# Will this change to a Trainium2 kernel pass its check?

The kernel runs 3 model parts in a row (vitl, musicgen, llama1b) on the 8 cores of one Trainium2 chip. It is written with Tile and Bass and kept as a source tree under src/, which a build step joins into one file. The check builds it, runs it in the instruction-level simulator with the race detector on, and compares the outputs with a reference. The source before the change passes.

## The change

~~~diff
--- a/src/common/arena.py
+++ b/src/common/arena.py
@@ -31,7 +31,7 @@
 _work, _top = _ends(_w, WORK)
 PLAN |= _work
 PLAN["vitl_entry"] = PLAN["llama_down"]
-PLAN["vitl_rows"] = (PLAN["vitl_wq"][0], PLAN["vitl_wo"][1])
+PLAN["vitl_rows"] = (PLAN["llama_down"][0] + 6 * KB, PLAN["llama_down"][0] + 14 * KB)
 PLAN["mg_rows"] = (PLAN["mg_wq"][0], PLAN["mg_wo"][1])
 PLAN["llama_hid"] = (PLAN["vitl_up"][0], PLAN["vitl_down"][1])
 assert BASE + _top <= END, BASE + _top - END
--- a/src/common/consts.py
+++ b/src/common/consts.py
@@ -20,10 +20,11 @@
     nc = k.nc
     g, v = nc.gpsimd, nc.vector
     with k.section("consts") as s:
+        s.dve(v.memset(c.zero[:], 0.0))
+        s.ends(s.dve, c.zero)
         s.pool(g.memset(c.ident[:], 1.0))
         s.pool(g.memset(c.mask[:], 0.0))
         s.pool(g.memset(c.power[:], -0.5))
-        s.dve(v.memset(c.zero[:], 0.0))
         s.pool(g.memset(c.ones[:], 1.0))
         s.pool(g.memset(c.dummy[:], 0.0))
         n = s.pool(g.memset(c.odd[:], 0.0))
@@ -44,7 +45,7 @@
             n = s.dve(v.tensor_copy(out=c.odd[:, t, 48 * t : 48 * t + 48], in_=c.ident[0:TILE, 1:TILE:2]))
         v.wait_ge(s.dve.sem, n)
         s.dve(v.tensor_scalar(out=c.odd8[:], in0=c.odd[:], scalar1=0.125, scalar2=None, op0=A.mult))
-        s.rest(*c.all())
+        s.rest(*(t for t in c.all() if t is not c.zero))
 def preload(k, func):
     with k.section("table") as s:
         s.act(k.nc.scalar.activation(out=k.consts.dummy[:, 1:2], in_=k.consts.dummy[:, 0:1], func=func))
--- a/src/common/fold.py
+++ b/src/common/fold.py
@@ -19,8 +19,8 @@
             if more is None:
                 s.dve(nc.vector.tensor_copy(out=out[:], in_=src))
             else:
-                s.dve(nc.vector.tensor_tensor(out=out[:], in0=src, in1=vec[more], op=A.add))
-                s.rest(vec.wide)
+                s.dve(nc.vector.tensor_tensor(out=out[:], in0=src, in1=more, op=A.add))
+                s.rest(*k.tensors_of(more))
             s.ends(s.dve, out)
         s.rest(bank)
 def scale(k, name, weights, vec, gain):
--- a/src/common/vectors.py
+++ b/src/common/vectors.py
@@ -22,6 +22,30 @@
         return self.raw[:, self.at[name]]
 def over_channels(src):
     return src.rearrange("(p j) -> p j", j=8)
-def one_each(src):
-    return src.rearrange("(p o) -> p o", o=1)
+class Columns:
+    def __init__(self, k, layer, spec):
+        self.k, self.layer, self.spec = k, layer, spec
+        width = sum(src.shape[1] for _, src in spec)
+        self.row = k.arena.place("vitl_entry", f"{layer}_row", [1, width], BF16)
+        self.wide = k.arena.place("const", f"{layer}_columns", [128, width // 128], F32)
+        self.at, n = {}, 0
+        for name, src in spec:
+            self.at[name] = slice(n, n + src.shape[1])
+            n += src.shape[1]
+    def load(self, engine):
+        for name, src in self.spec:
+            engine.dma_start(out=self.row[:, self.at[name]], in_=src)
+    def spread(self, bank):
+        k, nc = self.k, self.k.nc
+        n = self.wide.shape[1]
+        with k.section(f"{self.layer}_columns") as s:
+            for i in range(n):
+                ins = nc.tensor.matmul(k.banks[bank][:, i : i + 1], lhsT=self.row[:, 128 * i : 128 * i + 128], rhs=k.consts.ones[:, 0:1], start=True, stop=True)
+            p = s.pe(ins)
+            nc.vector.wait_ge(s.pe.sem, p)
+            s.dve(nc.vector.tensor_copy(out=self.wide[:], in_=k.banks[bank][:, 0:n]))
+            s.rest(self.row, self.wide, k.consts.ones, k.banks[bank])
+    def __getitem__(self, name):
+        at = self.at[name]
+        return self.wide[:, at.start // 128 : at.stop // 128]
 
--- a/src/schedule.py
+++ b/src/schedule.py
@@ -48,9 +48,9 @@
     fold.products(k, "vitl_fold", [vitl_mlp.products(v)], 3)
     v.vec.widen()
     fold.biases(k, "vitl_fold_out", [vitl_mlp.products(v)], 3)
+    vitl_mlp.prepare(k, v)
     vitl_own.after_attention(k, v, 0)
     x.normed(first)
-    vitl_mlp.prepare(k, v)
     fold.products(k, "mg_fold", mg_prepare.products(m), 2)
     m.vec.widen()
     fold.biases(k, "mg_fold_out", mg_prepare.products(m), 2)
@@ -128,8 +128,9 @@
     for q in (0, 1):
         k.nc.sync.dma_start(out=outs[2][:, 1024 * q : 1024 * q + 1024], in_=l.all[:, q, :])
 def enter(k, v, m, l, llama):
+    vitl_enter.load(k, v)
     v.first.load(k.nc.scalar)
-    vitl_enter.load(k, v)
+    v.cols.load(k.nc.scalar)
     consts.build(k)
     k.stream.pump(v.loads(), "vitl_load")
     v.vec.load(k.nc.scalar)
@@ -141,6 +142,7 @@
     l.vec.load(k.nc.gpsimd)
     v.first.widen()
     vitl_enter.flip(k, v)
+    v.cols.spread(7)
     vitl_enter.heads(k, v, 0)
     vitl_enter.heads(k, v, 1)
 
--- a/src/vitl/attn.py
+++ b/src/vitl/attn.py
@@ -8,6 +8,6 @@
 def mix(k, p, h):
     w = k.half[h]
     with k.section(f"vitl_mix{h}") as s:
-        mix_half(k, s, w, lambda t: [(k.half[c // 2].v[:, c % 2, :], 96) for c in range(4)], p.wo, p.first["bv"])
-        s.rest(*w.probs, *k.flipT, *(k.half[i].v for i in (0, 1)), w.mixT, p.wo, p.first.wide, k.consts.ident, *k.banks.half(h))
+        mix_half(k, s, w, lambda t: [(k.half[c // 2].v[:, c % 2, :], 96) for c in range(4)], p.wo, p.cols["bv"])
+        s.rest(*w.probs, *k.flipT, *(k.half[i].v for i in (0, 1)), w.mixT, p.wo, p.cols.wide, k.consts.ident, *k.banks.half(h))
 
--- a/src/vitl/enter.py
+++ b/src/vitl/enter.py
@@ -4,7 +4,7 @@
 from src.common.warm import warm
 from src.common.project import q_and_k, values
 from src.vitl.config import EPS
-WARM = (10, 4, 4)
+WARM = (9, 3, 3)
 DVE_TILES = 5
 def load(k, p):
     for c in range(3):
@@ -52,7 +52,7 @@
     w = k.half[h]
     with k.section(f"vitl_heads{h}") as s:
         hT = lambda j: p.hT[:, j, 192 * h : 192 * h + 192]
-        q_and_k(k, s, w, hT, p.wq, p.wk, p.first["bq"], p.first["bk"])
+        q_and_k(k, s, w, hT, p.wq, p.wk, p.cols["bq"], p.cols["bk"])
         values(k, s, w, hT, p.wv)
-        s.rest(w.qT, w.kT, w.v, p.hT, p.wq, p.wk, p.wv, p.first.wide, k.banks.of(h, 0, 1), k.banks.of(h, 1, 1))
+        s.rest(w.qT, w.kT, w.v, p.hT, p.wq, p.wk, p.wv, p.cols.wide, k.banks.of(h, 0, 1), k.banks.of(h, 1, 1))
 
--- a/src/vitl/mlp.py
+++ b/src/vitl/mlp.py
@@ -5,7 +5,7 @@
 from src.vitl.config import GATE
 WARM = (8, 0)
 def products(p):
-    return [p.up], p.vec, "b_m", p.bup, "bup"
+    return [p.up], p.vec, "b_m", p.bup, p.cols["bup"]
 def prepare(k, p):
     with k.section("vitl_gate_bias") as s:
         s.dve(k.nc.vector.tensor_scalar(out=p.bgate[:], in0=p.bup[:], scalar1=GATE, scalar2=None, op0=A.mult))
--- a/src/vitl/plan.py
+++ b/src/vitl/plan.py
@@ -1,6 +1,6 @@
 from src.common.norm import Moments
 from src.common.ops import BF16, F32, OWN
-from src.common.vectors import Vectors, one_each, over_channels
+from src.common.vectors import Columns, Vectors, over_channels
 class Plan:
     def __init__(self, k):
         a, ins = k.arena, k.ins
@@ -17,9 +17,10 @@
         self.bo, self.bdown = entry("vitl_bo", [1, 1024]), entry("vitl_bdown", [1, 1024])
         self.gate = [a.place("flipT", f"vitl_gate{t}", [128, 192], F32, at=1536 * t) for t in (0, 1)]
         self.moments = [Moments(k, "vitl_entry", f"mx{c}") for c in range(3)]
-        c, e = over_channels, one_each
-        self.first = Vectors(k, "vitl", [("g_a", c(i["g_a"][:])), ("b_a", c(i["b_a"][:])), ("bq", e(i["b_q"][:])), ("bk", e(i["b_k"][:])), ("bv", e(i["b_v"][:]))])
-        self.vec = Vectors(k, "vitl_m", [("g_m", c(i["g_m"][:])), ("b_m", c(i["b_m"][:])), ("bup", i["b_up"][:].rearrange("(m p) -> p m", p=128))])
+        c = over_channels
+        self.first = Vectors(k, "vitl", [("g_a", c(i["g_a"][:])), ("b_a", c(i["b_a"][:]))])
+        self.vec = Vectors(k, "vitl_m", [("g_m", c(i["g_m"][:])), ("b_m", c(i["b_m"][:]))])
+        self.cols = Columns(k, "vitl", [(n, i[b][:].unsqueeze(0)) for n, b in (("bq", "b_q"), ("bk", "b_k"), ("bv", "b_v"), ("bup", "b_up"))])
         self.bup = a.place("const", "vitl_up_bias", [128, 4], F32)
         self.bgate = a.place("const", "vitl_gate_bias", [128, 4], F32)
     def loads(self):
~~~

## Review

The change moves vitl_rows, adds a Columns class with its row in vitl_entry and its wide tile in const, and loads bias rows by DMA. Where do the arena's regions lie, and how does src/common/arena.py place tiles within them?

~~~text
$ cat -n src/common/arena.py | sed -n '1,80p'
1	from src.common.ops import BF16, F32
2	SIZE = {BF16: 2, F32: 4}
3	BASE, END = 16512, 229344
4	KB = 1024
5	WEIGHTS = {
6	    "vitl_wq": 2 * KB, "vitl_wk": 2 * KB, "vitl_wv": 2 * KB, "vitl_wo": 2 * KB,
7	    "vitl_up": 8 * KB, "vitl_down": 8 * KB,
8	    "mg_wq": 2 * KB, "mg_wk": 2 * KB, "mg_wv": 2 * KB, "mg_wo": 2 * KB,
9	    "mg_cq": 2 * KB, "mg_ck": 1536, "mg_cv": 1536, "mg_co": 2 * KB,
10	    "mg_up": 8 * KB, "mg_down": 8 * KB,
11	    "llama_gate": 32 * KB, "llama_up": 32 * KB, "llama_down": 32 * KB,
12	}
13	WORK = {
14	    "norm": 4 * 2 * KB,
15	    "hT": 2 * 3 * KB,
16	    "send": 4 * 2 * KB,
17	    "recv": 4 * 2 * KB,
18	    "probs": 4 * 1536,
19	    "flipT": 2 * 1536,
20	    "heads": 3840,
21	    "own": 4 * 2 * KB,
22	    "const": 4 * KB,
23	}
24	def _ends(start, sizes):
25	    out = {}
26	    for name, size in sizes.items():
27	        out[name] = (start, start + size)
28	        start += size
29	    return out, start
30	PLAN, _w = _ends(0, WEIGHTS)
31	_work, _top = _ends(_w, WORK)
32	PLAN |= _work
33	PLAN["vitl_entry"] = PLAN["llama_down"]
34	PLAN["vitl_rows"] = (PLAN["vitl_wq"][0], PLAN["vitl_wo"][1])
35	PLAN["mg_rows"] = (PLAN["mg_wq"][0], PLAN["mg_wo"][1])
36	PLAN["llama_hid"] = (PLAN["vitl_up"][0], PLAN["vitl_down"][1])
37	assert BASE + _top <= END, BASE + _top - END
38	class Arena:
39	    def __init__(self, nc):
40	        self.nc, self.used = nc, {}
41	    def place(self, region, name, shape, dtype, at=None):
42	        lo, hi = PLAN[region]
43	        size = SIZE[dtype]
44	        for n in shape[1:]:
45	            size *= n
46	        if at is None:
47	            at = self.used.get(region, 0)
48	            self.used[region] = at + (size + 31) // 32 * 32
49	        assert lo + at + size <= hi, (region, name, at, size, hi - lo)
50	        return self.nc.alloc_sbuf_tensor_at(name, list(shape), dtype, offset=BASE + lo + at)
~~~

The lines show vitl_entry is the whole 32 KB llama_down range and vitl_rows moves from the vitl_wq to vitl_wo range into llama_down plus 6 KB to plus 14 KB, inside vitl_entry; place checks only a region's end. Which tiles does src/vitl/plan.py put in vitl_entry, with what sizes?

~~~text
$ cat -n src/vitl/plan.py | sed -n '1,60p'
1	from src.common.norm import Moments
2	from src.common.ops import BF16, F32, OWN
3	from src.common.vectors import Vectors, one_each, over_channels
4	class Plan:
5	    def __init__(self, k):
6	        a, ins = k.arena, k.ins
7	        i = self.ins = {n.removeprefix("vitl_"): ins[n] for n in ins if n.startswith("vitl_")}
8	        self.wq, self.wk, self.wv = (a.place(f"vitl_{n}", f"vitl_{n}", [128, 8, 128], BF16) for n in ("wq", "wk", "wv"))
9	        self.wo = a.place("vitl_wo", "vitl_wo", [128, 1024], BF16)
10	        self.up = a.place("vitl_up", "vitl_up", [128, 8, 512], BF16)
11	        self.down = a.place("vitl_down", "vitl_down", [128, 4, 1024], BF16)
12	        entry = lambda name, shape, dtype=BF16: a.place("vitl_entry", name, shape, dtype)
13	        self.x = [entry(f"x{c}", [128, 1024]) for c in range(3)]
14	        self.n = [entry(f"xn{c}", [128, 1024]) for c in range(3)]
15	        self.hT = entry("xT", [128, 8, 384])
16	        self.xown = [entry(f"xown{h}", [OWN, 1024]) for h in (0, 1)]
17	        self.bo, self.bdown = entry("vitl_bo", [1, 1024]), entry("vitl_bdown", [1, 1024])
18	        self.gate = [a.place("flipT", f"vitl_gate{t}", [128, 192], F32, at=1536 * t) for t in (0, 1)]
19	        self.moments = [Moments(k, "vitl_entry", f"mx{c}") for c in range(3)]
20	        c, e = over_channels, one_each
21	        self.first = Vectors(k, "vitl", [("g_a", c(i["g_a"][:])), ("b_a", c(i["b_a"][:])), ("bq", e(i["b_q"][:])), ("bk", e(i["b_k"][:])), ("bv", e(i["b_v"][:]))])
22	        self.vec = Vectors(k, "vitl_m", [("g_m", c(i["g_m"][:])), ("b_m", c(i["b_m"][:])), ("bup", i["b_up"][:].rearrange("(m p) -> p m", p=128))])
23	        self.bup = a.place("const", "vitl_up_bias", [128, 4], F32)
24	        self.bgate = a.place("const", "vitl_gate_bias", [128, 4], F32)
25	    def loads(self):
26	        i = self.ins
27	        t = lambda n: i[n][:, :].rearrange("(p j) e -> p j e", j=8)
28	        return [(self.wk, t("w_k")), (self.wq, t("w_q")), (self.wv, t("w_v")), (self.wo, i["w_o"][:, :]), (self.up, t("w_up")),
29	                (self.bo, i["b_o"][:].unsqueeze(0)), (self.down, i["w_down"][:, :].rearrange("(m p) e -> p m e", p=128)),
30	                (self.bdown, i["b_down"][:].unsqueeze(0))]
~~~

By plan.py lines 13-15, x takes 0-6 KB of vitl_entry, xn 6-12 KB and xT 12-18 KB, so vitl_rows now covers xn and 2 KB of xT. Which places in src/common use the region?

~~~text
$ grep -rnE '_rows"|\.place\(|_rows'"'"'|PLAN\[' src/common
src/common/norm.py:4:        self.raw = k.arena.place(region, f"{name}_raw", [128, 2, 6], F32)
src/common/norm.py:5:        self.mv = k.arena.place(region, f"{name}_mv", [128, 2], F32)
src/common/norm.py:6:        self.rs = k.arena.place(region, f"{name}_rs", [128, 2], F32)
src/common/arena.py:33:PLAN["vitl_entry"] = PLAN["llama_down"]
src/common/arena.py:34:PLAN["vitl_rows"] = (PLAN["vitl_wq"][0], PLAN["vitl_wo"][1])
src/common/arena.py:35:PLAN["mg_rows"] = (PLAN["mg_wq"][0], PLAN["mg_wo"][1])
src/common/arena.py:36:PLAN["llama_hid"] = (PLAN["vitl_up"][0], PLAN["vitl_down"][1])
src/common/arena.py:42:        lo, hi = PLAN[region]
src/common/work.py:8:        self.rows = place("vitl_rows", f"vitl_rows{h}", [TILE, 2, 1024], BF16)
src/common/work.py:9:        self.rows1 = place("mg_rows", f"mg_rows{h}", [TILE, 2, 1024], BF16)
src/common/consts.py:5:        place = lambda name, shape, dtype=BF16: k.arena.place("const", name, shape, dtype)
src/common/vectors.py:6:        self.raw = k.arena.place("const", f"{layer}_raw", [128, width], BF16)
src/common/vectors.py:7:        self.wide = k.arena.place("const", f"{layer}_wide", [128, width], F32)
~~~

work.py line 8 puts rows in vitl_rows; line 9 puts rows1 in mg_rows. In what order does src/schedule.py emit the sections, and where do the loads stand?

~~~text
$ cat -n src/schedule.py | sed -n '1,80p'
1	import concourse.bass as bass
2	from concourse import mybir
3	from src.common import consts, fold
4	from src.common.core import Core
5	from src.common.exchange import Exchange
6	from src.common.ops import BF16, F
7	from src.common.stream import Stream
8	from src.common.work import Half
9	from src.llama1b import down as llama_down
10	from src.llama1b import gate as llama_gate
11	from src.llama1b import rows as llama_rows
12	from src.llama1b.plan import Plan as LlamaPlan
13	from src.musicgen import attn as mg_attn
14	from src.musicgen import cross as mg_cross
15	from src.musicgen import mlp as mg_mlp
16	from src.musicgen import own as mg_own
17	from src.musicgen import prepare as mg_prepare
18	from src.musicgen.plan import Plan as MgPlan
19	from src.vitl import attn as vitl_attn
20	from src.vitl import enter as vitl_enter
21	from src.vitl import mlp as vitl_mlp
22	from src.vitl import own as vitl_own
23	from src.vitl.plan import Plan as VitlPlan
24	E = mybir.EngineType
25	def store(k, out, h, rows):
26	    for t in (0, 1):
27	        at = 96 * (2 * h + t)
28	        k.nc.sync.dma_start(out=out[at : at + 96, :], in_=rows[:, t, :])
29	def run(tc, ins, outs):
30	    k = Core(tc, ins, outs)
31	    k.ds = bass.ds
32	    k.stream = Stream(k)
33	    k.half = [Half(k, h) for h in (0, 1)]
34	    k.flipT = [k.arena.place("flipT", f"flipT{t}", [128, 768], BF16) for t in (0, 1)]
35	    v, m, l = VitlPlan(k), MgPlan(k), LlamaPlan(k)
36	    k.x = Exchange(k, [t for w in k.half for t in (*w.recv, w.norm, w.rows, w.rows1)])
37	    with tc.manual_schedule(engines={E.Activation, E.DVE, E.Pool, E.SP}):
38	        stages(k, v, m, l, outs)
39	    k.x.close()
40	def stages(k, v, m, l, outs):
41	    first, second = k.half
42	    x, llama = k.x, l.loads()
43	    enter(k, v, m, l, llama)
44	    vitl_attn.rows(k, v, 0)
45	    vitl_attn.mix(k, v, 0)
46	    x.scatter_half(first)
47	    vitl_attn.rows(k, v, 1)
48	    fold.products(k, "vitl_fold", [vitl_mlp.products(v)], 3)
49	    v.vec.widen()
50	    fold.biases(k, "vitl_fold_out", [vitl_mlp.products(v)], 3)
51	    vitl_own.after_attention(k, v, 0)
52	    x.normed(first)
53	    vitl_mlp.prepare(k, v)
54	    fold.products(k, "mg_fold", mg_prepare.products(m), 2)
55	    m.vec.widen()
56	    fold.biases(k, "mg_fold_out", mg_prepare.products(m), 2)
57	    vitl_attn.mix(k, v, 1)
58	    x.scatter_half(second)
59	    consts.preload(k, F.Sigmoid)
60	    k.stream.pump(llama[0:3], "llama_load0", behind=[first.norm])
61	    vitl_mlp.up(k, v, 0)
62	    vitl_own.after_attention(k, v, 1)
63	    x.normed(second)
64	    vitl_mlp.down(k, v, 0)
65	    x.scatter_half(first)
66	    vitl_own.result(k, v, 0)
67	    x.normed(first)
68	    x.result(first, first.rows, 6)
69	    mg_prepare.heads(k, m)
70	    vitl_mlp.up(k, v, 1)
71	    consts.preload(k, F.Exp)
72	    k.stream.pump(llama[3:6], "llama_load3", behind=[first.norm])
73	    mg_attn.rows(k, m, 0)
74	    vitl_mlp.down(k, v, 1)
75	    x.scatter_half(second)
76	    mg_attn.mix(k, m, 0)
77	    x.scatter_half(first)
78	    vitl_own.result(k, v, 1)
79	    x.normed(second)
80	    x.result(second, second.rows, 6)
~~~

The first 80 lines give part of the main order. In what order does the rest of src/schedule.py put the pumps and stores?

~~~text
$ cat -n src/schedule.py | sed -n '80,150p'
80	    x.result(second, second.rows, 6)
81	    mg_own.after_attention(k, m, 0)
82	    x.normed(first)
83	    mg_prepare.source(k, m)
84	    mg_prepare.later(k, m)
85	    mg_attn.rows(k, m, 1)
86	    k.stream.pump(llama[6:9], "llama_load6", behind=[first.norm])
87	    mg_cross.rows(k, m, 0)
88	    mg_attn.mix(k, m, 1)
89	    x.scatter_half(second)
90	    mg_cross.mix(k, m, 0)
91	    x.scatter_half(first)
92	    mg_own.after_attention(k, m, 1)
93	    x.normed(second)
94	    store(k, outs[0], 0, first.rows)
95	    mg_own.after_cross(k, m, 0)
96	    x.normed(first)
97	    mg_cross.rows(k, m, 1)
98	    k.stream.pump(llama[9:12], "llama_load9", behind=[first.norm])
99	    store(k, outs[0], 1, second.rows)
100	    mg_mlp.up(k, m, 0)
101	    mg_cross.mix(k, m, 1)
102	    x.scatter_half(second)
103	    mg_mlp.down(k, m, 0)
104	    x.scatter_half(first)
105	    mg_own.after_cross(k, m, 1)
106	    x.normed(second)
107	    l.vec.widen()
108	    mg_own.result(k, m, 0)
109	    x.result(first, first.rows1, 4)
110	    mg_mlp.up(k, m, 1)
111	    consts.preload(k, F.Silu)
112	    llama_rows.flip(k, l)
113	    mg_mlp.down(k, m, 1)
114	    x.scatter_half(second)
115	    llama_rows.pick(k, l)
116	    store(k, outs[1], 0, first.rows1)
117	    llama_rows.scale(k, l)
118	    llama_gate.gate(k, l)
119	    mg_own.result(k, m, 1)
120	    x.result(second, second.rows1, 4)
121	    store(k, outs[1], 1, second.rows1)
122	    for q in (0, 1):
123	        llama_down.down(k, l, q)
124	        x.scatter(q, l.send[q], l.recv[q])
125	    for q in (0, 1):
126	        llama_down.own(k, l, q)
127	        x.gather(6 + q, l.y[q][:], l.all[:, q, :])
128	    for q in (0, 1):
129	        k.nc.sync.dma_start(out=outs[2][:, 1024 * q : 1024 * q + 1024], in_=l.all[:, q, :])
130	def enter(k, v, m, l, llama):
131	    v.first.load(k.nc.scalar)
132	    vitl_enter.load(k, v)
133	    consts.build(k)
134	    k.stream.pump(v.loads(), "vitl_load")
135	    v.vec.load(k.nc.scalar)
136	    k.stream.pump(m.loads(), "mg_load")
137	    consts.preload(k, F.Exp)
138	    vitl_enter.norm(k, v)
139	    vitl_enter.load_own(k, v)
140	    m.vec.load(k.nc.gpsimd)
141	    l.vec.load(k.nc.gpsimd)
142	    v.first.widen()
143	    vitl_enter.flip(k, v)
144	    vitl_enter.heads(k, v, 0)
145	    vitl_enter.heads(k, v, 1)
~~~

The sections name tensors through ends and rest, and the change calls k.tensors_of. How do Section.ends, Section.rest and Core.tensors_of in core.py order accesses?

~~~text
$ cat -n src/common/core.py | sed -n '1,70p'
1	from concourse import mybir
2	from src.common.arena import Arena
3	from src.common.banks import Banks
4	ENGINES = ("pe", "act", "dve", "pool", "sp")
5	SETS = 8
6	class Count:
7	    def __init__(self, sem):
8	        self.sem, self.n = sem, 0
9	    def __call__(self, ins, by=1):
10	        ins.then_inc(self.sem, by)
11	        self.n += by
12	        return self.n
13	class Section:
14	    def __init__(self, core, name):
15	        self.core, self.name, self.done, self.others = core, name, {}, []
16	        turn = core.turn % SETS
17	        core.turn += 1
18	        self.pe, self.act, self.dve, self.pool, self.sp = (Count(s) for s in core.sets[turn])
19	    def __enter__(self):
20	        self.guard = self.core.tc.tile_critical(name=self.name, done=self.done)
21	        self.guard.__enter__()
22	        return self
23	    def ends(self, count, *tensors):
24	        self.done.setdefault((count.sem, count.n), []).extend(t[:] for t in tensors)
25	    def rest(self, *tensors):
26	        self.others += [t[:] for t in tensors]
27	    def __exit__(self, *exc):
28	        for count in (self.pe, self.act, self.dve, self.pool, self.sp):
29	            if count.n:
30	                self.done.setdefault((count.sem, count.n), []).extend(self.others)
31	        return self.guard.__exit__(*exc)
32	class Core:
33	    def __init__(self, tc, ins, outs):
34	        self.tc, self.nc, self.ins, self.outs = tc, tc.nc, ins, outs
35	        self.arena, self.banks = Arena(tc.nc), Banks(tc.nc)
36	        self.sets = [[tc.alloc_semaphore(f"s{i}_{e}") for e in ENGINES] for i in range(SETS)]
37	        self.turn = 0
38	    def section(self, name):
39	        return Section(self, name)
40	    def tensors_of(self, *views, but=()):
41	        found = {v.tensor.name: v.tensor for v in (x[:] for x in views)}
42	        for t in but:
43	            found.pop(t[:].tensor.name, None)
44	        return list(found.values())
~~~

The rows tiles move onto xn and xT, and later onto llama_down weights, so the load order decides. In what order does src/llama1b/plan.py give its loads and which tiles does it place where?

~~~text
$ cat -n src/llama1b/plan.py | sed -n '1,60p'
1	from src.common.ops import BF16, F32
2	from src.common.vectors import Vectors, over_channels
3	from src.llama1b.config import ROWS
4	class Plan:
5	    def __init__(self, k):
6	        a, ins = k.arena, k.ins
7	        self.ins = {n.removeprefix("llama1b_"): ins[n] for n in ins if n.startswith("llama1b_")}
8	        pieces = lambda n, shape: [a.place(f"llama_{n}", f"llama_{n}{i}", shape, BF16, at=8192 * i) for i in range(4)]
9	        self.gate, self.up, self.down = pieces("gate", [128, 4, 1024]), pieces("up", [128, 4, 1024]), pieces("down", [128, 2, 2048])
10	        hid = lambda name, shape, dtype=BF16: a.place("llama_hid", f"l_{name}", shape, dtype)
11	        self.hT = hid("hT", [128, 16, ROWS])
12	        self.hid = hid("hid", [ROWS, 1024])
13	        self.hidT = hid("hidT", [128, 8, ROWS])
14	        self.act = hid("act", [ROWS, 1024], F32)
15	        self.picked = hid("picked", [ROWS, 1024])
16	        self.y = [a.place("probs", f"l_y{q}", [12, 1024], BF16, at=0) if q == 0 else hid("y1", [12, 1024]) for q in (0, 1)]
17	        self.scale = a.place("const", "l_scale", [ROWS, 4], F32)
18	        w = k.half[0]
19	        self.rows, self.send, self.recv, self.all = w.rows1, w.send, w.recv, w.norm
20	        g = self.ins["g_m"]
21	        self.vec = Vectors(k, "llama", [("g0", over_channels(g[0:1024])), ("g1", over_channels(g[1024:2048]))])
22	    def wide(self, name):
23	        w = self.ins[name]
24	        for half in (0, 1):
25	            rows = w[1024 * half : 1024 * half + 1024, :].rearrange("(p j) e -> p j e", j=8)
26	            for q in (0, 4):
27	                yield rows[:, q : q + 4, :]
28	    def loads(self):
29	        rows = self.ins["w_down"][:, :].rearrange("(m p) e -> p m e", p=128)
30	        both = [x for pair in zip(zip(self.gate, self.wide("w_gate")), zip(self.up, self.wide("w_up"))) for x in pair]
31	        return both + [(t, rows[:, 2 * i : 2 * i + 2, :]) for i, t in enumerate(self.down)]
~~~

llama loads() puts four gate and four up pieces first, so llama[8] is down0 at 0-8 KB of llama_down, pumped at schedule.py line 86; first.rows now takes 6-10 KB, if Half places [96,2,1024] BF16 in turn. The store at line 94 comes after. Which pages in docs describe tensors that share bytes?

~~~text
$ grep -rnE 'overlap|same bytes|another tensor|alloc_sbuf_tensor_at|shared_outs|stale' docs
(library or docs, not printed)
~~~

How does src/common/work.py place rows and rows1?

~~~text
$ cat -n src/common/work.py | sed -n '1,40p'
1	from src.common.norm import Moments
2	from src.common.ops import BF16, F32, HALF, OWN, TILE
3	class Half:
4	    def __init__(self, k, h):
5	        place, self.h = k.arena.place, h
6	        tiles = lambda region, name: [place(region, f"{name}{2 * h + t}", [TILE, 1024], BF16, at=(2 * h + t) * 2048) for t in (0, 1)]
7	        self.send, self.recv = tiles("send", "send"), tiles("recv", "recv")
8	        self.rows = place("vitl_rows", f"vitl_rows{h}", [TILE, 2, 1024], BF16)
9	        self.rows1 = place("mg_rows", f"mg_rows{h}", [TILE, 2, 1024], BF16)
10	        self.norm = place("norm", f"norm{h}", [TILE, 2, 1024], BF16)
11	        self.hT = place("hT", f"hT{h}", [128, 8, HALF], BF16)
12	        self.qT = place("heads", f"qT{h}", [128, HALF], BF16)
13	        self.kT = place("heads", f"kT{h}", [128, HALF], BF16)
14	        self.v = place("heads", f"v{h}", [TILE, 2, 128], BF16)
15	        self.mixT = place("heads", f"mixT{h}", [128, HALF], BF16)
16	        self.probs = [place("probs", f"probs{2 * h + t}", [TILE, 2, 384], BF16, at=(2 * h + t) * 1536) for t in (0, 1)]
17	        self.hidT = place("probs", f"hidT{h}", [128, 4, HALF], BF16, at=3072 * h)
18	        self.peak, self.total, self.inv = ([place("const", f"{n}{2 * h + t}", [TILE, 2], F32) for t in (0, 1)] for n in ("peak", "total", "inv"))
19	        self.yn = place("send", f"yn{h}", [OWN, 1024], BF16, at=4096 * h)
20	        self.top = place("own", f"top{h}", [OWN, 1024], BF16)
21	        self.low = place("own", f"low{h}", [OWN, 1024], BF16)
22	        self.moments = Moments(k, "const", f"m{h}")
23	    def softmax_rows(self):
24	        return *self.probs, *self.peak, *self.total, *self.inv
~~~

work.py line 8 confirms rows of 4 KB each, thus 6-10 KB and 10-14 KB; schedule.py lines 94 and 99 are the readers. The grep in docs pointed to docs/trainium-docs/programming-models/02-tile.md, among its matches lines 48, 62, 87 and 154. What do its lines 80-159 say of aliases?

~~~text
$ cat -n docs/trainium-docs/programming-models/02-tile.md | sed -n '80,159p'
(library or docs, not printed)
~~~

02-tile.md line 154, for tile_critical sections with done=, concerns tensors that alloc_sbuf_tensor_at puts on common bytes, each with a name of its own: for accesses not inside a section's body, and between a body and the code around it, Tile orders them as it does overlapping accesses to one tensor. It excepts placements that have the same name and tensors with an SBTensorHandle built by the kernel. By arithmetic, first.rows 6-10 KB meets llama_down0 0-8 KB, loaded at schedule.py line 86 before the store at line 94.

## Verdict

1. The change moves vitl_rows to llama_down plus 6 to 14 KB. work.py line 8 gives 4 KB per half: first.rows 6-10 KB, second.rows 10-14 KB. Before, it lay on vitl_wq to vitl_wo, away from llama_down.
2. llama1b/plan.py lines 8-9 and 28-31 list eight gate and up pieces, then down, 8 KB each. Line 86 of schedule.py pumps llama[6:9], thus down0 at 0-8 KB; line 98 pumps down1 at 8-16 KB.
3. The stores read first.rows at line 94 and second.rows at line 99. The manual schedule lists SP (schedule.py line 37), and both pumps are written before the store of the rows they cover. So down0 overwrites 6-8 KB before line 94 reads, and down1 overwrites 10-14 KB before line 99. Order exists, so no race; the content is another tensor's.
4. Rows also cover xn and xT. Peers write at line 68, after exchanges that need this core's mix of half 0, which reads v of both halves (attn.py line 11), thus after both heads: likely closed.
5. Columns: the row is a new place in vitl_entry, and spread lists row, wide, ones and bank 7 in rest; q_and_k's readers list cols.wide. fold.biases lists the tensor of more. Closed.
6. The zero memset is the first DVE count of its section, listed by ends. prepare still follows biases. Closed.
7. Step 3 weighs most: bad read.

Forecast: bad read.

## The check

~~~text
tile_stack_vitl_musicgen_llama1b.py: 38 modules, 1167 lines
E   concourse.bass_interp.WorkerFailure: Worker process crashed during simulation: 1 (exit code 1), 2 (exit code 1), 3 (exit code 1), 4 (exit code 1), 5 (exit code 1), 6 (exit code 1), 7 (exit code 1), 8 (exit code 1)
E   Worker 1 raised RuntimeError: Attempt to read data for sbuf tensor timed_kernel/vitl_rows0_98 (id: 10) accessed memory that's potentially conflicting with
E     - timed_kernel/llama_down0_214 (debug: Some(OpDebugInfo(OpDebugInfoData { op_name: None, tensorizer_id: None, filename: Some("tile_stack_vitl_musicgen_llama1b.py"), lineno: Some(69), bass_funcname: Some("common_arena__Arena.place"), kernel_name: Some("test_tile_stack_vitl_musicgen_llama1b:timed_kernel"), 
E    [len(self.mem_ids) = 149]
E   caused by RuntimeError: in instruction I-2029: OpDebugInfo(OpDebugInfoData { op_name: None, tensorizer_id: None, filename: Some("tile_stack_vitl_musicgen_llama1b.py"), lineno: Some(1031), bass_funcname: Some("schedule__store"), kernel_name: Some("test_tile_stack_vitl_musicgen_llama1b:timed_kernel"), 
E   (The other workers' errors are in this exception's `raised`, and on stderr.)
1 failed
~~~

## Finding the cause

The check confirmed a read of vitl_rows0 in store that meets llama_down0, as the offsets gave; the build raised no refusal. Both rows tiles have arrived by schedule.py line 80. Does storing each before the pump that covers its bytes cure both stale reads, with the new placement kept?

The message names vitl_rows0, read by schedule.store, and llama_down0. The change to PLAN["vitl_rows"] in arena.py puts first.rows at 6-10 KB and second.rows at 10-14 KB of llama_down. llama1b/plan.py line 8 puts down0 at 0-8 KB and down1 at 8-16 KB, and its loads() gives them the indices 8 and 9. SP keeps the written order: schedule.py line 86 of the old source pumps llama[6:9], so down0 fills 6-8 KB before the store of first.rows at line 94. Line 98 pumps llama[9:12], so down1 fills 10-14 KB before the store of second.rows at line 99, the next stale read had the run gone on. The results arrive from lines 68 and 80, so both stores can stand ahead of those pumps.

~~~diff
--- a/src/schedule.py
+++ b/src/schedule.py
@@ -83,6 +83,7 @@
     mg_prepare.source(k, m)
     mg_prepare.later(k, m)
     mg_attn.rows(k, m, 1)
+    store(k, outs[0], 0, first.rows)
     k.stream.pump(llama[6:9], "llama_load6", behind=[first.norm])
     mg_cross.rows(k, m, 0)
     mg_attn.mix(k, m, 1)
@@ -91,12 +92,11 @@
     x.scatter_half(first)
     mg_own.after_attention(k, m, 1)
     x.normed(second)
-    store(k, outs[0], 0, first.rows)
     mg_own.after_cross(k, m, 0)
     x.normed(first)
     mg_cross.rows(k, m, 1)
+    store(k, outs[0], 1, second.rows)
     k.stream.pump(llama[9:12], "llama_load9", behind=[first.norm])
-    store(k, outs[0], 1, second.rows)
     mg_mlp.up(k, m, 0)
     mg_cross.mix(k, m, 1)
     x.scatter_half(second)
~~~

The check will likely pass: each store reads its rows before down0 or down1 is loaded over them, and Tile makes those loads wait for the stores. The remaining risk is a fault in another part of the change that the crash had hidden.

~~~text
tile_stack_vitl_musicgen_llama1b.py: 38 modules, 1167 lines
Relative error of output 0 in the simulator: 3.859e-03
Relative error of output 1 in the simulator: 5.946e-03
Relative error of output 2 in the simulator: 6.979e-03
1 passed
~~~

The fix was run again with one part left out at a time (lines of the changed kernel):
- src/schedule.py:86: needed; without it: E   AssertionError: relative error 7.065226e-01 > 2e-2 in output 0
- src/schedule.py:94: needed; without it: E   concourse.bass_interp.WorkerFailure: Worker process crashed during simulation: 1 (exit code 1), 2 (exit code 1), 3 (exit code 1), 4 (exit code 1), 5 (exit code 1), 7 (exit code 1)
- src/schedule.py:98: needed; without it: E   AssertionError: relative error 7.077010e-01 > 2e-2 in output 0
- src/schedule.py:99: needed; without it: E   concourse.bass_interp.WorkerFailure: Worker process crashed during simulation: 1 (exit code 1), 2 (exit code 1), 3 (exit code 1), 4 (exit code 1), 5 (exit code 1), 6 (exit code 1), 7 (exit code 1)

## Why

The change to PLAN["vitl_rows"] in src/common/arena.py put vitl_rows0 at 6-10 KB and vitl_rows1 at 10-14 KB of llama_down, where llama_down0 takes 0-8 KB and llama_down1 8-16 KB. src/schedule.py pumped llama_down0 at line 86, before the store of first.rows at line 94, and the check stopped on that read of vitl_rows0. The pump at line 98 likewise preceded the store of second.rows. Moving both stores ahead of those pumps passed with the new placement kept; with either late store left in beside the early ones, workers crashed, though those two runs print no tensor.

In these runs the store of a rows tile failed where a load onto its bytes was written between its x.result and the store; it held where no such load stood between them.

Read before the verdict: src/common/arena.py:1-80, src/vitl/plan.py:1-60, src/schedule.py:1-80, src/schedule.py:80-150, src/common/core.py:1-70, src/llama1b/plan.py:1-60, src/common/work.py:1-40, docs/trainium-docs/programming-models/02-tile.md:80-159.
